# Will this change to a Trainium2 kernel pass its check?

The kernel runs 3 model parts in a row (qformer, siglip, santa) on the 8 cores of one Trainium2 chip. It is written with Tile and Bass and kept as a source tree under src/, which a build step joins into one file. The check builds it, runs it in the instruction-level simulator with the race detector on, and compares the outputs with a reference. The source before the change passes.

## The change

~~~diff
--- a/src/common/arena.py
+++ b/src/common/arena.py
@@ -2,7 +2,7 @@
 BF16, F32 = mybir.dt.bfloat16, mybir.dt.float32
 ZONES = {
     "const": 5120,
-    "vec": 23552,
+    "vec": 26624,
     "act": 21760,
     "a0": 22528,
     "a1": 22528,
--- a/src/common/exchange.py
+++ b/src/common/exchange.py
@@ -16,9 +16,9 @@
             form = {kind: pattern, "sizes": sizes}
             total += self.cc.remote_dma_broadcast_einops(dst, src, remote_sem=self.slots[name], **form)
         self.cc.wait_inc(self.slots[name], total, acquire=list(self.posts[name]))
-    def swap(self, name, sends, other=1):
+    def swap(self, name, sends):
         for arm in self.kit.tc.SwitchCoreId([mybir.EngineType.Pool], n=NODE):
-            route = self.route(arm.logical, arm.logical ^ other)
+            route = self.route(arm.logical, arm.logical ^ 1)
             for dst, src in sends:
                 self.cc.remote_dma(dst, src, remote_sem=self.slots[name], **route)
             total = len(sends) * engines(route)
--- a/src/common/matmul.py
+++ b/src/common/matmul.py
@@ -15,6 +15,13 @@
         rows = slice(base, base + in_.shape[0])
         ins = s.kit.pe.transpose(out, in_, s.kit.consts.eye[rows, rows])
     return s.mark("pe", ins)
+def columns(s, bank, pieces, out):
+    kit = s.kit
+    for col, first, row in pieces:
+        spot = kit.f32(bank)[first : first + row.shape[1], col : col + 1]
+        ins = kit.pe.matmul(spot, row, kit.consts.ones[:, 0:1], start=True, stop=True)
+    made = s.mark("pe", ins)
+    return copy(s, "dve", out[:, :], kit.f32(bank)[:, : out.shape[1]], [made])
 def add_col(s, engine, out, in_, col, after=(), scale=None):
     if engine == "act":
         return s.op("act", after, s.kit.act.activation, out, in_, ACT.Identity, bias=col)
--- a/src/common/mesh.py
+++ b/src/common/mesh.py
@@ -5,7 +5,7 @@
     **{f"qformer_w_{n}": (None, QUAD) for n in ("q", "k", "v", "cq", "ck", "cv", "up")},
     **{f"qformer_b_{n}": (QUAD,) for n in ("q", "k", "v", "cq", "ck", "cv", "up")},
     "qformer_w_down": (QUAD, None),
-    "qformer_mem": (("core_b", "hbm"), None),
+    "qformer_mem": ("hbm", None),
     **{f"siglip_w_{n}": (None, EIGHTH) for n in ("q", "k", "v")},
     **{f"siglip_b_{n}": (EIGHTH,) for n in ("q", "k", "v")},
     "siglip_w_up": (None, QUAD),
--- a/src/common/order.py
+++ b/src/common/order.py
@@ -1,7 +1,7 @@
 from contextlib import contextmanager
 ENGINES = ("pe", "act", "dve", "pool")
 RING = 8
-VECTORS = 5
+VECTORS = 4
 class Lines:
     def __init__(self, tc):
         names = [*ENGINES, *(f"load{k}" for k in range(RING)), *(f"vec{k}" for k in range(VECTORS))]
--- a/src/qformer/close.py
+++ b/src/qformer/close.py
@@ -35,7 +35,7 @@
         chain(s, out, pairs[:4], picked[:1] if picked else (), start=False, stop=False)
         marks.append(chain(s, out, pairs[4:], picked[1:] if picked else (), start=False))
     return marks
-def norm(s, plan, banks, turn_banks, projected, out, columns, fill=None, evacuate=None):
+def norm(s, plan, banks, turn_banks, projected, out, columns, fill=None):
     kit, stats = s.kit, plan.stats.view(2, 128)
     chunks = [rows.region(kit, bank) for bank in banks]
     root, _ = statistics(s, stats, chunks, c.EPS, [[m] for m in projected])
@@ -46,8 +46,6 @@
     ]
     if fill:
         fill()
-    if evacuate:
-        evacuate()
     marks = []
     for i, engine in enumerate(("dve", "act")):
         bank = kit.bf16(turn_banks[i])
@@ -55,7 +53,7 @@
         flipped = flips(s, [(spots[t], plan.xn[:, 3 * i + t :: K]) for t in range(3)], ready)
         for t in range(3):
             k = slice(3 * i + t, 3 * i + t + 1)
-            gain, bias = columns[:, 0, k], columns[:, 1, k]
+            gain, bias = columns[:, k], columns[:, slice(K + k.start, K + k.stop)]
             marks.append(affine_col(s, engine, out[:, 3 * i + t, :], spots[t], gain, bias, [flipped]))
     return marks
 
--- a/src/qformer/cross.py
+++ b/src/qformer/cross.py
@@ -8,8 +8,8 @@
     s.wait("pe", *normed)
     for at, cols in ((out[:, 0:128], A), (out[LOW, 128:256], B)):
         done = chain(s, at, [(plan.w_cq[:, t, cols], plan.x1T[:, t, :]) for t in range(c.TILES)])
-    a = add_col(s, "dve", plan.cq_a[:, :], out[:, 0:128], plan.b_cq[:, 0:1], [done], scale=c.SCALE)
-    return a, add_col(s, "dve", plan.cq_b[:, :], out[LOW, 128:256], plan.b_cq[LOW, 1:2], scale=c.SCALE)
+    a = add_col(s, "dve", plan.cq_a[:, :], out[:, 0:128], plan.cols_cross[:, 0:1], [done], scale=c.SCALE)
+    return a, add_col(s, "dve", plan.cq_b[:, :], out[LOW, 128:256], plan.cols_cross[LOW, 1:2], scale=c.SCALE)
 def head(plan, h):
     if h < 2:
         at = slice(h * 64, (h + 1) * 64)
--- a/src/qformer/layer.py
+++ b/src/qformer/layer.py
@@ -1,61 +1,78 @@
 from src.common.exchange import gather, scatter
 from src.common.matmul import preload, warm
 from src.common.order import section
-from src.qformer import close, cross, fold, mlp, selfattn, source
+from src.qformer import close, cross, fold, mlp, scalars, selfattn, source
 from src.siglip import config as after
 ROWS = "R p n -> S p R n"
 FIRST = (6, 1)
 def self_attention(kit, plan, wires):
     consts = kit.consts
     with section(kit, "self_attention") as s:
-        warm(s, 9, 7)
+        warm(s, 7, 7)
+        biased = scalars.self_attention(s, plan, 6)
+        for engine in ("act", "dve"):
+            s.wait(engine, biased)
+        warm(s, 2, 7)
         turned = selfattn.turn(s, plan)
         scores, v_0, v_1 = selfattn.project(s, plan, turned)
+        evacs = [source.turn(s, plan, 0, 2, "act")]
         exps, v_1 = selfattn.soften(s, plan, scores, v_1)
-        marks, turned, mixed = selfattn.mix(s, plan, exps, (v_0, v_1))
+        def fill(h):
+            if h == 0:
+                evacs.append(source.turn_rest(s, plan, 0, 3, "dve"))
+            if h == 2:
+                evacs.append(source.turn(s, plan, 1, 7, "dve"))
+        marks, _, mixed = selfattn.mix(s, plan, exps, (v_0, v_1), fill)
+        out = [evac() for evac in evacs]
+        later = [
+            source.turn(s, plan, 2, 4, "act"),
+            source.turn(s, plan, 3, 0, "dve"),
+            source.turn_rest(s, plan, 2, 5, "act"),
+        ]
+        out += [evac() for evac in later]
+        for mark, bank in zip(out, (2, 3, 7, 4, 0, 5)):
+            s.banks([mark], bank)
         s.keep(mixed, plan.mix1)
         s.banks([mixed[0]], 6)
         s.banks([mixed[1]], 1)
-        s.banks(turned, 4, 0, 5)
         s.keep([marks[2]], plan.xs, plan.x, plan.xqT, plan.xsT, plan.w_q, plan.w_k, plan.w_v)
         s.keep([marks[2]], plan.q_a, plan.q_b, plan.k_a, plan.k_b)
-        s.keep([marks[2]], plan.v, plan.p, plan.pT, plan.b_q, plan.b_k, plan.b_v)
-        s.banks([marks[2]], 2, 3, 7)
-        s.rest(*plan.soft.tensors, consts.eye, consts.zeros)
+        s.keep([marks[2]], plan.v, plan.p, plan.pT)
+        s.rest(plan.mem, plan.memT, plan.cols_self, *plan.soft.tensors, consts.eye, consts.zeros, consts.ones)
     wires.post("mix1", [gather(plan.all1[:, :, :], plan.mix1[:, :], ROWS)])
-def source_rows(kit, plan, wires):
-    with section(kit, "source_rows") as s:
-        out = [source.turn(s, plan, 0, 2, "act"), source.turn(s, plan, 1, 3, "dve")]
-        out.append(source.turn_rest(s, plan, 7, "act"))
+def source_keys(kit, plan, wires, stream):
+    with section(kit, "source_keys") as s:
         started = close.residual(s, FIRST, plan.b_o, plan.x)
-        s.op("pool", (), kit.pool.tensor_copy, plan.norm_a[:, :, :], plan.norm_a16[:, :, :])
-        s.keep(out, plan.memT, plan.mem)
-        for mark, bank in zip(out, (2, 3, 7)):
-            s.banks([mark], bank)
-        s.keep([started], plan.x, plan.b_o, kit.consts.eye, kit.consts.ones)
+        biased = scalars.source(s, plan, 3)
+        a = source.keys(s, plan, 2, [biased])
+        gate = s.gate(a)
+        normed = scalars.first_norm(s, plan, 7)
+        s.keep([a], plan.ck_a)
+        s.banks([a], 2)
+        s.banks([biased], 3)
+        s.banks([normed], 7)
+        s.keep([started], plan.x, plan.b_o, kit.consts.eye)
+        s.keep([normed], kit.consts.ones)
         s.banks([started], *FIRST)
-        s.rest(plan.norm_a, plan.norm_a16)
-    wires.swap("rows", [(plan.memT[:, 2:4, :, :], plan.memT[:, 0:2, :, :])], other=2)
+        s.rest(plan.memT, plan.w_ck, plan.cols_source)
+    stream.batch("vec1", gate)
+    wires.swap("keys a", source.swap(plan, "keys a"))
 def first_close(kit, plan, wires, stream):
     with section(kit, "first_pick") as s:
         picked = close.pick(s, plan, plan.all1)
-        gate = s.gate(picked[0])
         s.keep(picked, plan.mixT)
         s.rest(plan.all1)
-    stream.batch("vec1", gate)
     with section(kit, "first_close") as s:
+        paired = source.pair_weights(s, plan)
         projected = close.project(s, plan, FIRST, plan.mixT, plan.w_o)
+        gate = s.gate(projected[1])
         evac = []
         def fill():
-            evac.append(source.keys(s, plan, 2))
-            paired = source.pair_weights(s, plan)
             evac.append(source.third_head(s, plan, 4, paired))
-        normed = close.norm(s, plan, FIRST, (0, 3), projected, plan.x1T, plan.norm_a, fill, lambda: evac.append(evac[0]()))
-        keys = evac.pop()
-        gate = s.gate(keys)
-        s.keep([keys], plan.ck_a)
-        s.banks([keys], 2)
-        out = evac[1]()
+            evac.append(scalars.cross(s, plan, 7))
+        normed = close.norm(s, plan, FIRST, (0, 3), projected, plan.x1T, plan.cols_a, fill)
+        s.banks(evac[1:], 7)
+        out = evac[0]()
         s.keep(out[:1], plan.ck_b)
         s.keep(out[1:], plan.v_2)
         s.banks(out, 4)
@@ -63,10 +80,9 @@
         s.banks([normed[2]], 0)
         s.banks([normed[5]], 3)
         s.banks([normed[2], normed[5]], *FIRST)
-        s.rest(plan.mixT, plan.xn, plan.w_o, plan.w_ck, plan.w_cv, plan.w_2, plan.memT, plan.b_ck)
-        s.rest(plan.norm_a, *plan.stats.tensors, kit.consts.eye, kit.consts.power)
+        s.rest(plan.mixT, plan.xn, plan.w_o, plan.w_ck, plan.w_cv, plan.w_2, plan.memT, plan.cols_source)
+        s.rest(plan.cols_a, *plan.stats.tensors, kit.consts.eye, kit.consts.power, kit.consts.ones)
     stream.batch("vec2", gate)
-    wires.swap("keys a", source.swap(plan, "keys a"))
     wires.swap("keys b", source.swap(plan, "keys b"))
 SCORES = (4, 5, 6, 7, 0, 1)
 CROSS_MIX = (5, 6)
@@ -89,12 +105,11 @@
         s.keep([asked[1]], plan.cq_a, plan.cq_b)
         s.keep(exps, plan.cp, plan.soft.sm)
         s.keep([exps[1], tops[1]], plan.soft.nb)
-        s.rest(plan.x1T, plan.w_cq, plan.b_cq, plan.ck_a, plan.v_2, plan.w_cv, plan.memT, kit.consts.eye)
+        s.rest(plan.x1T, plan.w_cq, plan.cols_cross, plan.ck_a, plan.v_2, plan.w_cv, plan.memT, kit.consts.eye)
     wires.swap("values", source.swap(plan, "values"))
     return exps
 def cross_attention(kit, plan, wires, stream):
     with section(kit, "cross_attention") as s:
-        s.op("pool", (), kit.pool.tensor_copy, plan.norm_c[:, :, :], plan.norm_c16[:, :, :])
         scored = cross.scores(s, plan, SCORES, (2,), ())
         gate = s.gate(scored[1])
         exps = [cross.exponentials(s, plan, 1, SCORES, ())]
@@ -108,7 +123,7 @@
         third = cross.turn(s, plan, 2, 4, cross.spread(s, plan, 2, exps[1]))
         turned.append(third("dve"))
         marks.append(cross.mix(s, plan, CROSS_MIX, 2, turned[2]))
-        mixed = selfattn.finish_mix(s, CROSS_MIX, marks, plan.b_cv, plan.mix2)
+        mixed = selfattn.finish_mix(s, CROSS_MIX, marks, plan.cols_cross[:, 2:4], plan.mix2)
         preload(s, kit.ACT.Gelu_apprx_tanh)
         s.keep(mixed, plan.mix2)
         s.banks([mixed[0]], 5)
@@ -119,7 +134,7 @@
         s.banks([turned[2]], 4)
         s.keep([scored[1]], plan.cq_b, plan.ck_b)
         s.keep([marks[2]], plan.cv, plan.cpT)
-        s.rest(plan.cp, plan.b_cv, plan.norm_c, plan.norm_c16)
+        s.rest(plan.cp, plan.cols_cross)
         s.rest(*plan.soft.tensors, kit.consts.eye, kit.consts.zeros, kit.consts.spill)
     stream.batch("w_up", gate)
     wires.post("mix2", [gather(plan.all2[:, :, :], plan.mix2[:, :], ROWS)])
@@ -129,6 +144,7 @@
         close.residual_turned(s, rows, plan.b_co, plan.x1T)
         pack.turn(s, 2)
         mlp.start(s, plan, sums)
+        s.wait("pe", scalars.second_norm(s, plan, 3))
         warmed = warm(s, 7, 3)
         picked = close.pick(s, plan, plan.all2)
         gate = s.gate(picked[0])
@@ -140,7 +156,7 @@
         projected = close.project(s, plan, rows, plan.mixT, plan.w_co)
         gate = s.gate(projected[1])
         s.keep(projected, plan.w_co)
-        normed = close.norm(s, plan, rows, (2, 3), projected, plan.x2T, plan.norm_c, lambda: warm(s, 10, 5))
+        normed = close.norm(s, plan, rows, (2, 3), projected, plan.x2T, plan.cols_c, lambda: warm(s, 10, 5))
         hid = [mlp.up(s, plan, pack, 0, banks[0], normed), mlp.up(s, plan, pack, 1, banks[1])]
         mlp.residual(s, plan, sums)
         for m in range(2, 6):
@@ -155,7 +171,7 @@
         s.banks([out[1]], 7)
         s.banks([hid[5]], 5, 6, 0, 1, 3)
         s.rest(plan.x2T, plan.mixT, plan.xn, plan.w_up, plan.w_down, plan.hid)
-        s.rest(pack.cols, plan.norm_c, *plan.stats.tensors, consts.eye, consts.power, consts.eye4, consts.zeros, consts.spill)
+        s.rest(pack.cols, plan.cols_c, *plan.stats.tensors, consts.eye, consts.power, consts.eye4, consts.zeros, consts.spill)
         s.banks([hid[5]], 2)
     stream.batch("w_o a of siglip", gate)
     wires.post("parts", [scatter(plan.parts[:, :], plan.part[:, :], "R (S r) n -> S (R r) n")])
--- a/src/qformer/loads.py
+++ b/src/qformer/loads.py
@@ -1,38 +1,28 @@
-from src.common.stream import by_blocks, by_rows, column, row
+from src.common.stream import by_blocks, by_rows, row
 from src.qformer import config as c
 def early_vectors(kit, plan):
     ins = kit.ins
-    heads = lambda name, low=(0, 64): head_columns(getattr(plan, name), ins["qformer_" + name], low)
-    b_o = row(plan.b_o, ins["qformer_b_o"])
-    return [*heads("b_k", (0,)), *heads("b_q", (0,))], heads("b_v"), [*heads("b_ck"), b_o, *columns(ins, plan.norm_a16, "a")]
+    rows = lambda *names: [row(getattr(plan, name), ins["qformer_" + name]) for name in names]
+    return rows("b_k", "b_q", "b_v"), rows("b_o", "b_ck", "g_a", "b_a")
 def source(kit, plan):
     ins = kit.ins
     load = lambda order, name: order(name, getattr(plan, name), ins["qformer_" + name])
-    mem = ins["qformer_mem"]
     yield "x", plan.xs, [(plan.xs[:, :, :], ins["qformer_x"].rearrange("(i p) n -> p i n", p=128))]
     yield from (load(by_blocks, name) for name in ("w_k", "w_q", "w_v"))
-    yield by_rows("mem", plan.mem, mem)
+    yield load(by_blocks, "mem")
     yield load(by_blocks, "w_ck")
     yield "w_o", plan.w_o, mix_rows(plan.w_o, ins["qformer_w_o"])
     yield load(by_blocks, "w_cv")
     yield load(by_blocks, "w_cq")
-    cols = [part for name in ("b_cq", "b_cv") for part in head_columns(getattr(plan, name), ins["qformer_" + name])]
-    yield "vec1", None, cols
+    yield "vec1", None, [row(getattr(plan, name), ins["qformer_" + name]) for name in ("b_cq", "b_cv")]
     yield "w_co", plan.w_co, mix_rows(plan.w_co, ins["qformer_w_co"])
     yield load(by_blocks, "w_up")
     yield load(by_rows, "w_down")
 def late_vectors(kit, plan, pack):
     ins = kit.ins
     yield from pack.load_flat("b_up", ins["qformer_b_up"])
-    for name in ("b_co", "b_down", "g_m", "b_m"):
+    for name in ("b_co", "b_down", "g_m", "b_m", "g_c", "b_c"):
         yield row(getattr(plan, name), ins["qformer_" + name])
-    yield from columns(ins, plan.norm_c16, "c")
-def head_columns(tensor, src, low=(0, 64)):
-    third = [(tensor, tensor[h : h + 64, 1:2], src[128:192].unsqueeze(1)) for h in low]
-    return [(tensor, tensor[:, 0:1], src[0:128].unsqueeze(1)), *third]
-def columns(ins, tensor, name):
-    for i, kind in enumerate("gb"):
-        yield column(tensor, tensor[:, i, :], ins[f"qformer_{kind}_{name}"])
 def mix_rows(dst, src):
     grouped = src.rearrange("(g j) n -> j g n", j=c.COLS)
     pairs = src.rearrange("(j h r) n -> h r j n", h=2, r=c.COLS)
--- a/src/qformer/plan.py
+++ b/src/qformer/plan.py
@@ -28,8 +28,8 @@
             setattr(self, name, tensor)
         wide = {"cp": bf(128, c.HEADS, c.SOURCE), "cpT": bf(128, c.HEADS * 8, c.HALF)}
         self.cp, self.cpT = lay("act", wide, at=3 * c.DIM * 2).values()
-        self.mem = kit.place("mem", "a0", 0, [128, 2, c.SOURCE_DIM])
-        after = {"memT": bf(128, 4, c.SOURCE_TILES, 128), "w_2": bf(128, c.SOURCE_TILES, 128), "v_2": bf(128, c.OWN)}
+        self.mem = kit.place("mem", "a0", 0, [128, 4, c.SOURCE_DIM])
+        after = {"memT": bf(128, c.SOURCE_TILES, c.OWN), "w_2": bf(128, c.SOURCE_TILES, 128), "v_2": bf(128, c.OWN)}
         self.memT, self.w_2, self.v_2 = lay("a1", after).values()
         self.w_ck, self.w_cv, self.w_o, self.w_co = lay(
             "a2",
@@ -81,7 +81,6 @@
             setattr(self, name, tensor)
     def posts(self):
         return {
-            "rows": [self.memT[:, 2:4, :, :]],
             "keys a": [self.ck_a[:, 1, :]],
             "keys b": [self.ck_b[:, 1, :]],
             "values": [self.cv[:, 4:8, :]],
@@ -92,15 +91,14 @@
         }
     def vectors(self, kit):
         row = lambda n: ([1, n], BF16)
-        items = dict.fromkeys(("b_q", "b_k", "b_v", "b_cq", "b_ck", "b_cv"), ([128, 2], BF16))
-        items |= {name: row(c.DIM) for name in ("b_o", "b_co", "b_down")}
-        items |= dict.fromkeys(("norm_a16", "norm_c16"), ([128, 2, c.TILES], BF16))
-        items |= dict.fromkeys(("norm_a", "norm_c"), ([128, 2, c.TILES], F32))
+        items = {name: row(c.COLS) for name in ("b_q", "b_k", "b_v", "b_cq", "b_ck", "b_cv")}
+        items |= {name: row(c.DIM) for name in ("b_o", "b_co", "b_down", "g_a", "b_a", "g_c", "b_c")}
+        items |= {f"cols_{name}": ([128, n], F32) for name, n in (("self", 6), ("source", 2), ("a", 12), ("cross", 4), ("c", 12))}
         items |= dict.fromkeys(("g_m", "b_m"), ([32, c.DIM], BF16))
         at = 0
         for name, tensor in kit.line_up("vec", items, at).items():
             setattr(self, name, tensor)
-        at = 6 * 32 + 3 * 2 * c.DIM + 2 * 32 + 2 * 64 + 2 * 2 * c.DIM
+        at = 6 * 384 + 7 * 2 * c.DIM + 3 * 32 + 2 * 64 + 2 * 2 * c.DIM
         self.soft = Soft(kit, "qs", "vec", at, 128, 12)
         self.stats = Stats(kit, "qn", "vec", at + Soft.size(12), 128, 3)
         self.end = at + Soft.size(12) + Stats.size(3)
--- /dev/null
+++ b/src/qformer/scalars.py
@@ -0,0 +1,31 @@
+from src.common.matmul import columns
+from src.qformer import config as c
+def heads(*rows):
+    pieces = []
+    for i, row in enumerate(rows):
+        third = row[:, 128:192]
+        pieces += [(2 * i, 0, row[:, 0:128]), (2 * i + 1, 0, third), (2 * i + 1, 64, third)]
+    return pieces
+def norm(gain, bias):
+    return [(i * c.TILES + k, 0, row[:, k :: c.TILES]) for i, row in enumerate((gain, bias)) for k in range(c.TILES)]
+def self_attention(s, plan, bank):
+    done = columns(s, bank, heads(plan.b_q, plan.b_k, plan.b_v), plan.cols_self)
+    s.keep([done], plan.b_q, plan.b_k, plan.b_v)
+    return done
+def source(s, plan, bank):
+    done = columns(s, bank, heads(plan.b_ck), plan.cols_source)
+    s.keep([done], plan.b_ck)
+    return done
+def first_norm(s, plan, bank):
+    done = columns(s, bank, norm(plan.g_a, plan.b_a), plan.cols_a)
+    s.keep([done], plan.g_a, plan.b_a, plan.cols_a)
+    return done
+def cross(s, plan, bank):
+    done = columns(s, bank, heads(plan.b_cq, plan.b_cv), plan.cols_cross)
+    s.keep([done], plan.b_cq, plan.b_cv, plan.cols_cross)
+    return done
+def second_norm(s, plan, bank):
+    done = columns(s, bank, norm(plan.g_c, plan.b_c), plan.cols_c)
+    s.keep([done], plan.g_c, plan.b_c, plan.cols_c)
+    return done
+
--- a/src/qformer/selfattn.py
+++ b/src/qformer/selfattn.py
@@ -28,10 +28,10 @@
     xq, _ = pick(s, plan, turned)
     columns(q[:, 0:128], plan.w_q, A, plan.xqT, after=[xq])
     q_done = columns(q[LOW, 128:256], plan.w_q, B, plan.xqT)
-    k_a_out = add_col(s, "act", plan.k_a[:, :], k_a, plan.b_k[:, 0:1], [k_a_done])
-    k_b_out = add_col(s, "act", plan.k_b[:, :], k_b, plan.b_k[LOW, 1:2], [k_b_done])
-    add_col(s, "dve", plan.q_a[:, :], q[:, 0:128], plan.b_q[:, 0:1], [q_done], scale=c.SCALE)
-    q_out = add_col(s, "dve", plan.q_b[:, :], q[LOW, 128:256], plan.b_q[LOW, 1:2], scale=c.SCALE)
+    k_a_out = add_col(s, "act", plan.k_a[:, :], k_a, plan.cols_self[:, 2:3], [k_a_done])
+    k_b_out = add_col(s, "act", plan.k_b[:, :], k_b, plan.cols_self[LOW, 3:4], [k_b_done])
+    add_col(s, "dve", plan.q_a[:, :], q[:, 0:128], plan.cols_self[:, 0:1], [q_done], scale=c.SCALE)
+    q_out = add_col(s, "dve", plan.q_b[:, :], q[LOW, 128:256], plan.cols_self[LOW, 1:2], scale=c.SCALE)
     v = []
     for i in range(2):
         out = kit.f32(i)[:, 0:192]
@@ -53,21 +53,22 @@
     exps = [expo(s, soft, h, p[:, h, :], scores[h][0], [tops[h]]) for h in range(3)]
     v_out = copy(s, "act", plan.v[:, 1, :], v_1[0], [v_1[1]])
     return exps, v_out
-def mix(s, plan, exps, v_marks):
+def mix(s, plan, exps, v_marks, fill):
     kit, soft, p = s.kit, plan.soft, plan.p
-    banks, turned = (4, 0, 5), []
+    banks, engines, turned = (4, 0, 5), ("dve", "dve", "act"), []
     for h in range(3):
         done = inverse(s, soft, slice(h, h + 1), [exps[h]])
         shared = share(s, "dve", soft, h, p[:, h, :], [done])
         tiles = kit.bf16(banks[h])[:, 0:256]
         moves = [(tiles[:, kt * 128 : (kt + 1) * 128], p[:, h, kt * 128 : (kt + 1) * 128]) for kt in range(2)]
         flipped = flips(s, moves, [shared])
-        turned.append(("dve", plan.pT[:, 2 * h : 2 * h + 2, :].rearrange("p k n -> p (k n)"), tiles, [flipped]))
+        fill(h)
+        turned.append((engines[h], plan.pT[:, 2 * h : 2 * h + 2, :].rearrange("p k n -> p (k n)"), tiles, [flipped]))
         if h:
             turned[h - 1] = copy(s, *turned[h - 1])
     turned[2] = copy(s, *turned[2])
     marks = [mix_head(s, MIX, plan.v, plan.pT, 2, h, [turned[h], *v_marks]) for h in range(3)]
-    return marks, turned, finish_mix(s, MIX, marks, plan.b_v, plan.mix1)
+    return marks, turned, finish_mix(s, MIX, marks, plan.cols_self[:, 4:6], plan.mix1)
 MIX = (6, 1)
 def mix_head(s, banks, v, p_turned, tiles, h, after):
     low, high = slice(0, 64), slice(64, 128)
--- a/src/qformer/source.py
+++ b/src/qformer/source.py
@@ -2,28 +2,27 @@
 from src.qformer import config as c
 K = c.SOURCE_TILES
 LOW, HIGH = slice(0, 64), slice(64, 128)
-def turn(s, plan, m, bank, engine):
+def turn(s, plan, m, bank, engine, after=()):
     spots = s.kit.bf16(bank).rearrange("p (k n) -> p k n", k=8)
-    flipped = flips(s, [(spots[:, k, :], plan.mem[:, m, k::K]) for k in range(8)])
-    return copy(s, engine, plan.memT[:, m, 0:8, :], spots, [flipped])
-def turn_rest(s, plan, bank, engine):
-    spots = s.kit.bf16(bank)[:, : 6 * 128].rearrange("p (m k n) -> p m k n", m=2, k=3)
-    flipped = flips(s, [(spots[:, m, k, :], plan.mem[:, m, 8 + k :: K]) for m in range(2) for k in range(3)])
-    return copy(s, engine, plan.memT[:, 0:2, 8:11, :], spots, [flipped])
-def blocks(out):
-    return out.rearrange("p (m n) -> p m n", m=4)
-def keys(s, plan, bank):
+    flipped = flips(s, [(spots[:, k, :], plan.mem[:, m, k::K]) for k in range(8)], after)
+    return lambda: copy(s, engine, plan.memT[:, 0:8, m * 128 : (m + 1) * 128], spots, [flipped])
+def turn_rest(s, plan, m, bank, engine, after=()):
+    spots = s.kit.bf16(bank)[:, : 6 * 128].rearrange("p (k n) -> p k n", k=3)
+    moves = [(spots[:, k, i * 128 : (i + 1) * 128], plan.mem[:, m + i, 8 + k :: K]) for i in range(2) for k in range(3)]
+    flipped = flips(s, moves, after)
+    return lambda: copy(s, engine, plan.memT[:, 8:11, m * 128 : (m + 2) * 128], spots, [flipped])
+def keys(s, plan, bank, biased):
     out = s.kit.f32(bank)
-    done = chain(s, blocks(out), [(plan.w_ck[:, t, 0:128], plan.memT[:, :, t, :]) for t in range(K)])
-    return lambda: add_col(s, "act", plan.ck_a[:, 0, :], out, plan.b_ck[:, 0:1], [done])
+    done = chain(s, out, [(plan.w_ck[:, t, 0:128], plan.memT[:, t, :]) for t in range(K)])
+    return add_col(s, "dve", plan.ck_a[:, 0, :], out, plan.cols_source[:, 0:1], [done, *biased])
 def pair_weights(s, plan):
     pool = s.kit.pool
     s.op("pool", (), pool.tensor_copy, plan.w_2[:, :, 0:64], plan.w_ck[:, :, 128:192])
     return s.op("pool", (), pool.tensor_copy, plan.w_2[:, :, 64:128], plan.w_cv[:, :, 128:192])
 def third_head(s, plan, bank, paired):
     out = s.kit.f32(bank)
-    done = chain(s, blocks(out), [(plan.w_2[:, t, :], plan.memT[:, :, t, :]) for t in range(K)], [paired])
-    k_out = lambda: add_col(s, "act", plan.ck_b[:, 0, :], out[LOW, :], plan.b_ck[LOW, 1:2], [done])
+    done = chain(s, out, [(plan.w_2[:, t, :], plan.memT[:, t, :]) for t in range(K)], [paired])
+    k_out = lambda: add_col(s, "act", plan.ck_b[:, 0, :], out[LOW, :], plan.cols_source[LOW, 1:2], [done])
     return lambda: (k_out(), copy(s, "dve", plan.v_2[HIGH, :], out[HIGH, :], [done]))
 def turn_back(s, plan, bank):
     spots = s.kit.bf16(bank)[:, 0:256].rearrange("p (m n) -> p m n", m=4)
@@ -32,8 +31,8 @@
 def values(s, plan, m, bank, engine):
     out = s.kit.f32(bank)
     for i in range(2):
-        pairs = [(plan.memT[:, m + i, t, :], plan.w_cv[:, t, 0:128]) for t in range(K)]
-        done = chain(s, out[:, i * 128 : (i + 1) * 128], pairs)
+        at = slice((m + i) * 128, (m + i + 1) * 128)
+        done = chain(s, out[:, i * 128 : (i + 1) * 128], [(plan.memT[:, t, at], plan.w_cv[:, t, 0:128]) for t in range(K)])
     spots = out[:, 0:256].rearrange("p (i n) -> p i n", i=2)
     return lambda: copy(s, engine, plan.cv[:, m : m + 2, 0:128], spots, [done])
 def swap(plan, name):
--- a/src/schedule.py
+++ b/src/schedule.py
@@ -35,7 +35,7 @@
         start(kit, one, two, three)
         stream.batch("w_o")
         qformer.self_attention(kit, one, wires)
-        qformer.source_rows(kit, one, wires)
+        qformer.source_keys(kit, one, wires, stream)
         qformer.first_close(kit, one, wires, stream)
         qformer.cross_start(kit, one, wires)
         qformer.cross_attention(kit, one, wires, stream)
@@ -65,7 +65,7 @@
         zeros = kit.consts.fill(s)
         kit.read_half("dve")
         read = s.op("dve", (), kit.dve.memset, three.own32[:, ds(kit.half["dve"], 1)], 0.0)
-        for line, loads in zip(("vec0", "vec3", "vec4"), early_vectors(kit, one)):
+        for line, loads in zip(("vec0", "vec3"), early_vectors(kit, one)):
             small(s, line, "act", loads)
         built = kit.consts.build(s)
         s.keep([preload(s, kit.ACT.Exp, [zeros])], kit.consts.spill)
~~~

## Review

The diff drops the rows swap, reduces VECTORS from 5 to 4, and in src/schedule.py passes stream into source_keys, which issues the vec1 batch in src/qformer/layer.py. Where are vector lines, batches, gates and the wires slots set and used across src/?

~~~text
$ grep -rnE 'VECTORS|"vec[0-9]"|\.batch\(|wires\.|small\(|def gate|def rest|def keep|def banks|"rows"' src
src/schedule.py:36:        stream.batch("w_o")
src/schedule.py:44:        wires.close()
src/schedule.py:51:        wires.close()
src/schedule.py:58:        wires.close()
src/schedule.py:62:    return [*loads[:at], ("vec2", None, vectors), *loads[at:]]
src/schedule.py:68:        for line, loads in zip(("vec0", "vec3", "vec4"), early_vectors(kit, one)):
src/schedule.py:69:            small(s, line, "act", loads)
src/common/stream.py:30:def small(s, line, queue, loads):
src/common/order.py:4:VECTORS = 5
src/common/order.py:7:        names = [*ENGINES, *(f"load{k}" for k in range(RING)), *(f"vec{k}" for k in range(VECTORS))]
src/common/order.py:30:    def gate(self, *marks):
src/common/order.py:36:    def keep(self, marks, *tensors):
src/common/order.py:39:    def rest(self, *tensors):
src/common/order.py:41:    def banks(self, marks, *numbers):
src/qformer/layer.py:25:    wires.post("mix1", [gather(plan.all1[:, :, :], plan.mix1[:, :], ROWS)])
src/qformer/layer.py:38:    wires.swap("rows", [(plan.memT[:, 2:4, :, :], plan.memT[:, 0:2, :, :])], other=2)
src/qformer/layer.py:45:    stream.batch("vec1", gate)
src/qformer/layer.py:68:    stream.batch("vec2", gate)
src/qformer/layer.py:69:    wires.swap("keys a", source.swap(plan, "keys a"))
src/qformer/layer.py:70:    wires.swap("keys b", source.swap(plan, "keys b"))
src/qformer/layer.py:93:    wires.swap("values", source.swap(plan, "values"))
src/qformer/layer.py:124:    stream.batch("w_up", gate)
src/qformer/layer.py:125:    wires.post("mix2", [gather(plan.all2[:, :, :], plan.mix2[:, :], ROWS)])
src/qformer/layer.py:138:    stream.batch("w_v of siglip", gate)
src/qformer/layer.py:160:    stream.batch("w_o a of siglip", gate)
src/qformer/layer.py:161:    wires.post("parts", [scatter(plan.parts[:, :], plan.part[:, :], "R (S r) n -> S (R r) n")])
src/qformer/layer.py:174:    stream.batch("w_o b of siglip", gate)
src/qformer/layer.py:175:    wires.post("xn0", [gather(plan.all_xn0T[:, :, :], plan.xn0T[:, :], ROWS)])
src/qformer/layer.py:177:    wires.post("y0", [gather(plan.all_y0[:, :, :], plan.y0[:, :], "R (t r) n -> S (R r) t n", t=2)])
src/qformer/plan.py:84:            "rows": [self.memT[:, 2:4, :, :]],
src/qformer/loads.py:20:    yield "vec1", None, cols
src/santa/layer.py:25:    wires.post("qkv", [scatter(plan.received[:, :, :], plan.sent[:, :], "R (S b) n -> S b R n")])
src/santa/layer.py:39:    wires.post("mix", [gather(plan.all_mix[:, :, :], plan.mix[:, :], ROWS)])
src/santa/layer.py:48:    wires.to_first("y2", lambda rank: [(plan.all_y2[:, rank, :], plan.y2[:, :])])
src/santa/attention.py:13:def keep_keys(s, plan, turned, engine):
src/siglip/layer.py:28:    stream.batch("w_up of siglip", gate)
src/siglip/layer.py:30:    wires.post("mix3", [scatter(plan.all_a[:, :, :], plan.mix_a[:, :, :], "R p S n -> S p R n"), thin])
src/siglip/layer.py:43:    stream.batch("w_o of santa", gate)
src/siglip/layer.py:63:    wires.post("parts3", [scatter(plan.parts[:, :], plan.part[:, :], "R (S r) n -> S (R r) n")])
src/siglip/layer.py:79:    stream.batch("w_q of santa", gate)
(43 lines in all)
~~~

The grep shows batches at src/schedule.py:36 and src/qformer/layer.py:45, 68 and 124, among others, and gate, keep, rest and banks in src/common/order.py:30-41. What does each order method do with marks and lines?

~~~text
$ cat -n src/common/order.py | sed -n '1,80p'
1	from contextlib import contextmanager
2	ENGINES = ("pe", "act", "dve", "pool")
3	RING = 8
4	VECTORS = 5
5	class Lines:
6	    def __init__(self, tc):
7	        names = [*ENGINES, *(f"load{k}" for k in range(RING)), *(f"vec{k}" for k in range(VECTORS))]
8	        self.semaphores = {name: tc.alloc_semaphore(name) for name in names}
9	        self.gate, self.opened = tc.alloc_semaphore("gate"), 0
10	def whole(tensor):
11	    return tensor[tuple(slice(None) for _ in tensor.shape)]
12	class Section:
13	    def __init__(self, kit, lines, done):
14	        self.kit, self.lines, self.done = kit, lines, done
15	        self.count, self.reached = {}, {}
16	        self.engines = {"pe": kit.pe, "act": kit.act, "dve": kit.dve, "pool": kit.pool, "sp": kit.sp}
17	    def mark(self, line, ins, by=1):
18	        ins.then_inc(self.lines[line], by)
19	        self.count[line] = self.count.get(line, 0) + by
20	        return line, self.count[line]
21	    def wait(self, engine, *marks):
22	        for mark in marks:
23	            line, n = mark
24	            if self.reached.get((engine, line), 0) < n:
25	                self.engines[engine].wait_ge(self.lines[line], n)
26	                self.reached[engine, line] = n
27	    def op(self, engine, after, call, *args, **kwargs):
28	        self.wait(engine, *after)
29	        return self.mark(engine, call(*args, **kwargs))
30	    def gate(self, *marks):
31	        self.wait("pool", *marks)
32	        lines = self.kit.lines
33	        self.kit.pool.nop().then_inc(lines.gate, 1)
34	        lines.opened += 1
35	        return lines.opened
36	    def keep(self, marks, *tensors):
37	        for line, n in marks:
38	            self.done.setdefault((self.lines[line], n), []).extend(whole(t) for t in tensors)
39	    def rest(self, *tensors):
40	        self.keep([*self.count.items()], *tensors)
41	    def banks(self, marks, *numbers):
42	        self.keep(marks, *(self.kit.arena.banks[k] for k in numbers))
43	@contextmanager
44	def section(kit, name):
45	    done = {}
46	    with kit.tc.tile_critical(name=name, done=done):
47	        s = Section(kit, kit.lines.semaphores, done)
48	        yield s
49	        s.rest()
~~~

Alongside src/common/order.py, the same grep pointed to src/schedule.py:36-69. In which order are stream, wires and vectors issued, and where is wires.close called?

~~~text
$ cat -n src/schedule.py | sed -n '1,80p'
1	from concourse import mybir
2	from concourse.bass import ds
3	from src.common.arena import Arena
4	from src.common.consts import Consts
5	from src.common.exchange import Exchange
6	from src.common.kit import Kit
7	from src.common.matmul import preload
8	from src.common.order import section
9	from src.common.stream import Stream, small
10	from src.qformer import layer as qformer
11	from src.qformer.loads import early_vectors
12	from src.qformer.loads import late_vectors as qformer_vectors
13	from src.qformer.loads import source as qformer_source
14	from src.qformer.plan import Plan as QformerPlan
15	from src.santa import layer as santa
16	from src.santa.loads import late_vectors as santa_vectors
17	from src.santa.loads import source as santa_source
18	from src.santa.plan import Plan as SantaPlan
19	from src.santa.plan import constants as santa_constants
20	from src.siglip import layer as siglip
21	from src.siglip.loads import late_vectors as siglip_vectors
22	from src.siglip.loads import source as siglip_source
23	from src.siglip.plan import Plan as SiglipPlan
24	def run(tc, ins, outs):
25	    with tc.nc.sbuf_tensor("slab", [128, Arena.total()], mybir.dt.uint8):
26	        kit = Kit(tc, ins, outs, tc.nc.sbuf_base - Arena.total())
27	        kit.consts = Consts(kit)
28	        one = QformerPlan(kit)
29	        two = SiglipPlan(kit, one.end)
30	        three = SantaPlan(kit, two.end)
31	        loads = [*qformer_source(kit, one), *siglip_source(kit, two), *santa_source(kit, three)]
32	        vectors = [*qformer_vectors(kit, one, two.pack), *siglip_vectors(kit, two), *santa_vectors(kit, three)]
33	        stream = Stream(kit, between(loads, vectors, "w_co"))
34	        wires = Exchange(kit, one.posts())
35	        start(kit, one, two, three)
36	        stream.batch("w_o")
37	        qformer.self_attention(kit, one, wires)
38	        qformer.source_rows(kit, one, wires)
39	        qformer.first_close(kit, one, wires, stream)
40	        qformer.cross_start(kit, one, wires)
41	        qformer.cross_attention(kit, one, wires, stream)
42	        qformer.feed_forward(kit, one, wires, stream, two.pack)
43	        qformer.hand_over(kit, one, wires, stream)
44	        wires.close()
45	        wires = Exchange(kit, two.posts(one))
46	        qformer.rows_out(kit, one, wires)
47	        siglip.attend(kit, two, wires, stream, one.all_xn0T)
48	        siglip.feed_forward(kit, two, wires, stream, one.all_y0)
49	        qformer.output(kit, one)
50	        siglip.hand_over(kit, two, wires, stream, three)
51	        wires.close()
52	        wires = Exchange(kit, three.posts(two))
53	        siglip.rows_out(kit, two, wires)
54	        santa.columns(kit, three, wires, two.all_xn3T)
55	        santa.attend(kit, three, wires)
56	        siglip.output(kit, two)
57	        santa.finish(kit, three, wires, two.x2_cols)
58	        wires.close()
59	        santa.output(kit, three)
60	def between(loads, vectors, name):
61	    at = [load[0] for load in loads].index(name) + 1
62	    return [*loads[:at], ("vec2", None, vectors), *loads[at:]]
63	def start(kit, one, two, three):
64	    with section(kit, "start") as s:
65	        zeros = kit.consts.fill(s)
66	        kit.read_half("dve")
67	        read = s.op("dve", (), kit.dve.memset, three.own32[:, ds(kit.half["dve"], 1)], 0.0)
68	        for line, loads in zip(("vec0", "vec3", "vec4"), early_vectors(kit, one)):
69	            small(s, line, "act", loads)
70	        built = kit.consts.build(s)
71	        s.keep([preload(s, kit.ACT.Exp, [zeros])], kit.consts.spill)
72	        two.pack.clear(s)
73	        blank = s.op("pool", [built], kit.pool.memset, three.all_y2[:, :, :], 0.0)
74	        s.keep([blank], three.all_y2)
75	        s.wait("pool", read)
76	        santa_constants(s, three)
~~~

schedule.py:34-44 shows one Exchange for the first part, built at 34 and closed at 44; order.py:30-42 shows gate waits on pool and keep maps a line count to whole tensors. The moved keys a swap lands in plan.ck_a: where is it placed, and where are mem and memT?

~~~text
$ cat -n src/qformer/plan.py | sed -n '1,80p'
1	from src.common.arena import BF16, F32
2	from src.common.norm import Stats
3	from src.common.softmax import Soft
4	from src.qformer import config as c
5	class Plan:
6	    def __init__(self, kit):
7	        bf = lambda *shape: (list(shape), BF16)
8	        lay = kit.line_up
9	        for name, tensor in lay(
10	            "act",
11	            {
12	                "xs": bf(128, 2, c.DIM),
13	                "x": bf(128, c.DIM),
14	                "xqT": bf(128, c.TILES, c.HALF),
15	                "w_q": bf(128, c.TILES, c.COLS),
16	                "w_k": bf(128, c.TILES, c.COLS),
17	                "w_v": bf(128, c.TILES, c.COLS),
18	                "xsT": bf(128, c.TILES, c.POSITIONS),
19	                "q_a": bf(128, c.HALF),
20	                "q_b": bf(64, c.HALF),
21	                "k_a": bf(128, c.POSITIONS),
22	                "k_b": bf(64, c.POSITIONS),
23	                "v": bf(128, 2, c.COLS),
24	                "p": bf(128, c.HEADS, c.POSITIONS),
25	                "pT": bf(128, c.HEADS * 2, c.HALF),
26	            },
27	        ).items():
28	            setattr(self, name, tensor)
29	        wide = {"cp": bf(128, c.HEADS, c.SOURCE), "cpT": bf(128, c.HEADS * 8, c.HALF)}
30	        self.cp, self.cpT = lay("act", wide, at=3 * c.DIM * 2).values()
31	        self.mem = kit.place("mem", "a0", 0, [128, 2, c.SOURCE_DIM])
32	        after = {"memT": bf(128, 4, c.SOURCE_TILES, 128), "w_2": bf(128, c.SOURCE_TILES, 128), "v_2": bf(128, c.OWN)}
33	        self.memT, self.w_2, self.v_2 = lay("a1", after).values()
34	        self.w_ck, self.w_cv, self.w_o, self.w_co = lay(
35	            "a2",
36	            {
37	                "w_ck": bf(128, c.SOURCE_TILES, c.COLS),
38	                "w_cv": bf(128, c.SOURCE_TILES, c.COLS),
39	                "w_o": bf(128, c.TILES, c.DIM),
40	                "w_co": bf(128, c.TILES, c.DIM),
41	            },
42	        ).values()
43	        self.w_up, self.w_down = lay("a3", {"w_up": bf(128, c.TILES, c.HIDDEN), "w_down": bf(128, c.TILES, c.DIM)}).values()
44	        self.ck_a, self.ck_b, self.cv = lay(
45	            "kv", {"ck_a": bf(128, 2, c.OWN), "ck_b": bf(64, 2, c.OWN), "cv": bf(128, 8, c.COLS)}
46	        ).values()
47	        self.w_cq, self.mixT, self.xn, self.x1T, self.x2T, self.hid, self.cq_a, self.cq_b = lay(
48	            "row",
49	            {
50	                "w_cq": bf(128, c.TILES, c.COLS),
51	                "mixT": bf(128, c.TILES, c.HALF),
52	                "xn": bf(128, c.DIM),
53	                "x1T": bf(128, c.TILES, c.HALF),
54	                "x2T": bf(128, c.TILES, c.HALF),
55	                "hid": bf(128, c.TILES, c.HALF),
56	                "cq_a": bf(128, c.HALF),
57	                "cq_b": bf(64, c.HALF),
58	            },
59	        ).values()
60	        self.rows, self.wide = lay("act", {"rows0": ([32, c.DIM], F32), "wide0": bf(32, c.NEXT)}, at=12288).values()
61	        self.wire(kit)
62	        self.vectors(kit)
63	    def wire(self, kit):
64	        bf = lambda *shape: (list(shape), BF16)
65	        placed = kit.line_up(
66	            "wire",
67	            {
68	                "mix1": bf(128, c.COLS),
69	                "all1": bf(128, 8, c.COLS),
70	                "mix2": bf(128, c.COLS),
71	                "all2": bf(128, 8, c.COLS),
72	                "part": bf(128, c.DIM),
73	                "parts": bf(128, c.DIM),
74	                "xn0T": bf(128, 32 * c.NEXT // 128),
75	                "all_xn0T": bf(128, 8, 32 * c.NEXT // 128),
76	                "y0": bf(32, c.DIM),
77	                "all_y0": bf(128, 2, c.DIM),
78	            },
79	        )
80	        for name, tensor in placed.items():
~~~

The diff edits swap in src/common/exchange.py, and schedule.py:34 builds it from posts. How does a swap signal and order a remote write, and what do swap and post wait for?

~~~text
$ cat -n src/common/exchange.py | sed -n '1,70p'
1	from concourse import mybir
2	from concourse.libnrt import PhysicalAddress, get_dma_mask_from_physical, logical_to_physical_core_id
3	from src.common.mesh import CORES
4	GROUP = [list(range(CORES))]
5	NODE = 128
6	class Exchange:
7	    def __init__(self, kit, posts):
8	        self.kit, self.posts = kit, posts
9	        shared = [ap for aps in posts.values() for ap in aps]
10	        self.context = kit.tc.collective(replica_groups=GROUP, shared_outs=shared, sems=len(posts))
11	        self.cc = self.context.__enter__()
12	        self.slots = dict(zip(posts, self.cc.sems, strict=True))
13	    def post(self, name, sends):
14	        total = 0
15	        for kind, dst, src, pattern, sizes in sends:
16	            form = {kind: pattern, "sizes": sizes}
17	            total += self.cc.remote_dma_broadcast_einops(dst, src, remote_sem=self.slots[name], **form)
18	        self.cc.wait_inc(self.slots[name], total, acquire=list(self.posts[name]))
19	    def swap(self, name, sends, other=1):
20	        for arm in self.kit.tc.SwitchCoreId([mybir.EngineType.Pool], n=NODE):
21	            route = self.route(arm.logical, arm.logical ^ other)
22	            for dst, src in sends:
23	                self.cc.remote_dma(dst, src, remote_sem=self.slots[name], **route)
24	            total = len(sends) * engines(route)
25	        self.cc.wait_inc(self.slots[name], total, acquire=list(self.posts[name]))
26	    def to_first(self, name, sends):
27	        slot = self.slots[name]
28	        for arm in self.kit.tc.SwitchCoreId([mybir.EngineType.Pool], n=NODE):
29	            rank = arm.logical % CORES
30	            for dst, src in sends(rank):
31	                self.cc.remote_dma(dst, src, remote_sem=slot, **self.route(arm.logical, arm.logical - rank))
32	            if rank == 0:
33	                total = sum(len(sends(r)) * engines(self.route(r, 0)) for r in range(CORES))
34	                self.cc.wait_inc(slot, total, acquire=list(self.posts[name]))
35	    @staticmethod
36	    def route(here, there):
37	        source, target = logical_to_physical_core_id(here), logical_to_physical_core_id(there)
38	        address = PhysicalAddress.from_phys(target)
39	        mask = get_dma_mask_from_physical(source, target)
40	        return {"pid": address.pnc, "routing_id": address.rid, "dma_engine_mask": mask}
41	    def close(self):
42	        self.context.__exit__(None, None, None)
43	def engines(route):
44	    return bin(route["dma_engine_mask"]).count("1")
45	def gather(dst, src, pattern, **sizes):
46	    return "repeat", dst, src, pattern, sizes
47	def scatter(dst, src, pattern, **sizes):
48	    return "rearrange", dst, src, pattern, sizes
~~~

The first grep pointed to small at src/common/stream.py:30, and the diff moves the vec1 batch ahead into source_keys. How do batches, gates and the ring order the loads, and at which name does the batch with the vec1 rows stop?

~~~text
$ cat -n src/common/stream.py | sed -n '1,80p'
1	from src.common.order import RING, section
2	class Stream:
3	    def __init__(self, kit, loads):
4	        self.kit, self.todo, self.turn = kit, list(loads), 0
5	    def batch(self, until, gate=None):
6	        kit = self.kit
7	        with section(kit, "stream") as s:
8	            if gate is not None:
9	                kit.sp.wait_ge(kit.lines.gate, gate)
10	            name, vectors = None, {}
11	            while name != until:
12	                name, tensor, parts = self.todo.pop(0)
13	                if name.startswith("vec"):
14	                    vectors.setdefault(name, []).extend(t for t, _, _ in parts)
15	                    for _, dst, src in parts:
16	                        s.mark(name, kit.sp.dma_start(dst, src), 16)
17	                    continue
18	                marks = []
19	                for dst, src in parts:
20	                    line = f"load{self.turn % RING}"
21	                    self.turn += 1
22	                    if s.count.get(line):
23	                        s.wait("sp", (line, s.count[line]))
24	                    marks.append(s.mark(line, kit.sp.dma_start(dst, src), 16))
25	                s.keep(marks, tensor)
26	            for line, tensors in vectors.items():
27	                s.keep([(line, s.count[line])], *unique(tensors))
28	def unique(tensors):
29	    return {id(tensor): tensor for tensor in tensors}.values()
30	def small(s, line, queue, loads):
31	    for _, dst, src in loads:
32	        mark = s.mark(line, s.engines[queue].dma_start(dst, src), 16)
33	    s.keep([mark], *unique(tensor for tensor, _, _ in loads))
34	def by_rows(name, tensor, src):
35	    return name, tensor, [(tensor[:, :, :], src.rearrange("(k p) n -> p k n", p=128))]
36	def by_blocks(name, tensor, src):
37	    return name, tensor, [(tensor[:, :, :], src.rearrange("(p k) n -> p k n", p=128))]
38	def column(tensor, dst, src):
39	    return tensor, dst, src.rearrange("(p k) -> p k", p=128)
40	def row(tensor, src, at=0):
41	    rows, n = tensor.shape[0], src.shape[0]
42	    src = src.unsqueeze(0)
43	    return tensor, tensor[:, at : at + n], src if rows == 1 else src.to_broadcast([rows, n])
~~~

The stream stops at vec1 by name, swap waits with acquire of its post, and mem and memT lie apart in a0 and a1. The new scalars use bank 6 without a PE wait in the section's code. What first writes bank 6, 2, 3 or 7 again in selfattn?

~~~text
$ cat -n src/qformer/selfattn.py | sed -n '1,80p'
1	from concourse.bass import ds
2	from src.common.matmul import add_col, chain, copy, flips
3	from src.common.softmax import expo, inverse, peak, share
4	from src.qformer import config as c
5	K = c.TILES
6	A, B = slice(0, 128), slice(128, 192)
7	LOW = slice(0, 64)
8	def turn(s, plan):
9	    marks = []
10	    for bank in (0, 1):
11	        tiles = s.kit.bf16(bank)[:, : 3 * 256]
12	        spots = tiles.rearrange("p (k i n) -> p k i n", k=3, i=2)
13	        flipped = flips(s, [(spots[:, k, i, :], plan.xs[:, i, 3 * bank + k :: K]) for k in range(3) for i in range(2)])
14	        out = plan.xsT[:, 3 * bank : 3 * bank + 3, :].rearrange("p k n -> p (k n)")
15	        marks.append(copy(s, "dve", out, tiles, [flipped]))
16	    return marks
17	def pick(s, plan, turned):
18	    half = s.kit.half["dve"]
19	    xq = copy(s, "dve", plan.xqT[:, :, :], plan.xsT[:, :, ds(half * c.HALF, c.HALF)], turned)
20	    return xq, copy(s, "dve", plan.x[:, :], plan.xs[:, ds(half, 1), :].squeeze(1))
21	def project(s, plan, turned):
22	    kit = s.kit
23	    q, k_a, k_b = kit.f32(2), kit.f32(3)[:, 0:256], kit.f32(4)[LOW, 0:256]
24	    def columns(out, w, cols, x, **more):
25	        return chain(s, out, [(w[:, t, cols], x[:, t, :]) for t in range(K)], **more)
26	    k_a_done = columns(k_a, plan.w_k, A, plan.xsT, each=[turned[0]] * 3 + [turned[1]] * 3)
27	    k_b_done = columns(k_b, plan.w_k, B, plan.xsT)
28	    xq, _ = pick(s, plan, turned)
29	    columns(q[:, 0:128], plan.w_q, A, plan.xqT, after=[xq])
30	    q_done = columns(q[LOW, 128:256], plan.w_q, B, plan.xqT)
31	    k_a_out = add_col(s, "act", plan.k_a[:, :], k_a, plan.b_k[:, 0:1], [k_a_done])
32	    k_b_out = add_col(s, "act", plan.k_b[:, :], k_b, plan.b_k[LOW, 1:2], [k_b_done])
33	    add_col(s, "dve", plan.q_a[:, :], q[:, 0:128], plan.b_q[:, 0:1], [q_done], scale=c.SCALE)
34	    q_out = add_col(s, "dve", plan.q_b[:, :], q[LOW, 128:256], plan.b_q[LOW, 1:2], scale=c.SCALE)
35	    v = []
36	    for i in range(2):
37	        out = kit.f32(i)[:, 0:192]
38	        done = chain(s, out, [(plan.xsT[:, t, i * 128 : (i + 1) * 128], plan.w_v[:, t, :]) for t in range(K)])
39	        v.append((out, done))
40	        if i == 0:
41	            scores = score(s, plan, q_out, k_a_out, k_b_out)
42	    v_0 = copy(s, "dve", plan.v[:, 0, :], v[0][0], [v[0][1]])
43	    return scores, v_0, v[1]
44	def score(s, plan, q, k_a, k_b):
45	    out = [s.kit.f32(bank)[:, 0:256] for bank in (5, 6, 7)]
46	    parts = (slice(0, 64), slice(64, 128))
47	    marks = [chain(s, out[h], [(plan.q_a[at, :], plan.k_a[at, :])], [q, k_a]) for h, at in enumerate(parts)]
48	    marks.append(chain(s, out[2], [(plan.q_b[:, :], plan.k_b[:, :])], [k_b]))
49	    return [*zip(out, marks)]
50	def soften(s, plan, scores, v_1):
51	    soft, p = plan.soft, plan.p
52	    tops = [peak(s, soft, slice(h, h + 1), scores[h][0], [scores[h][1]]) for h in range(3)]
53	    exps = [expo(s, soft, h, p[:, h, :], scores[h][0], [tops[h]]) for h in range(3)]
54	    v_out = copy(s, "act", plan.v[:, 1, :], v_1[0], [v_1[1]])
55	    return exps, v_out
56	def mix(s, plan, exps, v_marks):
57	    kit, soft, p = s.kit, plan.soft, plan.p
58	    banks, turned = (4, 0, 5), []
59	    for h in range(3):
60	        done = inverse(s, soft, slice(h, h + 1), [exps[h]])
61	        shared = share(s, "dve", soft, h, p[:, h, :], [done])
62	        tiles = kit.bf16(banks[h])[:, 0:256]
63	        moves = [(tiles[:, kt * 128 : (kt + 1) * 128], p[:, h, kt * 128 : (kt + 1) * 128]) for kt in range(2)]
64	        flipped = flips(s, moves, [shared])
65	        turned.append(("dve", plan.pT[:, 2 * h : 2 * h + 2, :].rearrange("p k n -> p (k n)"), tiles, [flipped]))
66	        if h:
67	            turned[h - 1] = copy(s, *turned[h - 1])
68	    turned[2] = copy(s, *turned[2])
69	    marks = [mix_head(s, MIX, plan.v, plan.pT, 2, h, [turned[h], *v_marks]) for h in range(3)]
70	    return marks, turned, finish_mix(s, MIX, marks, plan.b_v, plan.mix1)
71	MIX = (6, 1)
72	def mix_head(s, banks, v, p_turned, tiles, h, after):
73	    low, high = slice(0, 64), slice(64, 128)
74	    first, second = s.kit.f32(banks[0]), s.kit.f32(banks[1])
75	    whole = [(first[(low, high)[h], 0:128], slice(0, 128))] if h < 2 else [(second[low, 0:64], low), (second[high, 0:64], high)]
76	    s.wait("pe", *after)
77	    for spot, positions in whole:
78	        done = chain(s, spot, [(v[:, t, h * 64 : (h + 1) * 64], p_turned[:, tiles * h + t, positions]) for t in range(tiles)])
79	    return done
80	def finish_mix(s, banks, marks, bias, out):
~~~

selfattn.py:47 first rewrites bank 6 after a PE wait on q_out, a later dve mark than biased; its waits for q and k_a also order banks 2 and 3, and the waits in lines 48 and 60-69 order banks 7, 4, 0 and 5. Does second_start in layer.py hold and release ones and bank 3?

~~~text
$ cat -n src/qformer/layer.py | sed -n '84,163p'
84	        s.banks(out[1:], 1)
85	        s.banks([asked[1]], 2)
86	        s.banks([third], 3)
87	        s.banks(exps[1:], 4, 5)
88	        s.banks(tops[1:], 6, 7)
89	        s.keep([asked[1]], plan.cq_a, plan.cq_b)
90	        s.keep(exps, plan.cp, plan.soft.sm)
91	        s.keep([exps[1], tops[1]], plan.soft.nb)
92	        s.rest(plan.x1T, plan.w_cq, plan.b_cq, plan.ck_a, plan.v_2, plan.w_cv, plan.memT, kit.consts.eye)
93	    wires.swap("values", source.swap(plan, "values"))
94	    return exps
95	def cross_attention(kit, plan, wires, stream):
96	    with section(kit, "cross_attention") as s:
97	        s.op("pool", (), kit.pool.tensor_copy, plan.norm_c[:, :, :], plan.norm_c16[:, :, :])
98	        scored = cross.scores(s, plan, SCORES, (2,), ())
99	        gate = s.gate(scored[1])
100	        exps = [cross.exponentials(s, plan, 1, SCORES, ())]
101	        first = cross.turn(s, plan, 0, 2, cross.spread(s, plan, 0, ()))
102	        tops = cross.peaks(s, plan, 2, SCORES, scored)
103	        turned = [first("act")]
104	        exps.append(cross.exponentials(s, plan, 2, SCORES, [tops]))
105	        second = cross.turn(s, plan, 1, 3, cross.spread(s, plan, 1, exps[0]))
106	        turned.append(second("dve"))
107	        marks = [cross.mix(s, plan, CROSS_MIX, h, turned[h]) for h in range(2)]
108	        third = cross.turn(s, plan, 2, 4, cross.spread(s, plan, 2, exps[1]))
109	        turned.append(third("dve"))
110	        marks.append(cross.mix(s, plan, CROSS_MIX, 2, turned[2]))
111	        mixed = selfattn.finish_mix(s, CROSS_MIX, marks, plan.b_cv, plan.mix2)
112	        preload(s, kit.ACT.Gelu_apprx_tanh)
113	        s.keep(mixed, plan.mix2)
114	        s.banks([mixed[0]], 5)
115	        s.banks([mixed[1]], 6)
116	        s.banks([exps[1][1]], 0, 1, 7)
117	        s.banks([turned[0]], 2)
118	        s.banks([turned[1]], 3)
119	        s.banks([turned[2]], 4)
120	        s.keep([scored[1]], plan.cq_b, plan.ck_b)
121	        s.keep([marks[2]], plan.cv, plan.cpT)
122	        s.rest(plan.cp, plan.b_cv, plan.norm_c, plan.norm_c16)
123	        s.rest(*plan.soft.tensors, kit.consts.eye, kit.consts.zeros, kit.consts.spill)
124	    stream.batch("w_up", gate)
125	    wires.post("mix2", [gather(plan.all2[:, :, :], plan.mix2[:, :], ROWS)])
126	def feed_forward(kit, plan, wires, stream, pack):
127	    consts, rows, sums, banks = kit.consts, (0, 1), (4, 7), (5, 6, 0, 1, 2, 3)
128	    with section(kit, "second_start") as s:
129	        close.residual_turned(s, rows, plan.b_co, plan.x1T)
130	        pack.turn(s, 2)
131	        mlp.start(s, plan, sums)
132	        warmed = warm(s, 7, 3)
133	        picked = close.pick(s, plan, plan.all2)
134	        gate = s.gate(picked[0])
135	        s.keep(picked, plan.mixT, plan.all2)
136	        s.banks([warmed], *rows, *sums, 3)
137	        s.rest(plan.x1T, plan.b_co, plan.b_down, consts.ones, consts.eye, consts.ones4, consts.zeros)
138	    stream.batch("w_v of siglip", gate)
139	    with section(kit, "feed_forward") as s:
140	        projected = close.project(s, plan, rows, plan.mixT, plan.w_co)
141	        gate = s.gate(projected[1])
142	        s.keep(projected, plan.w_co)
143	        normed = close.norm(s, plan, rows, (2, 3), projected, plan.x2T, plan.norm_c, lambda: warm(s, 10, 5))
144	        hid = [mlp.up(s, plan, pack, 0, banks[0], normed), mlp.up(s, plan, pack, 1, banks[1])]
145	        mlp.residual(s, plan, sums)
146	        for m in range(2, 6):
147	            hid.append(mlp.up(s, plan, pack, m, banks[m]))
148	            mlp.down(s, plan, m - 2, sums, hid[m - 2])
149	        mlp.down(s, plan, 4, sums, hid[4])
150	        summed = mlp.down(s, plan, 5, sums, hid[5])
151	        out = mlp.finish(s, plan, sums, summed)
152	        preload(s, kit.ACT.Exp)
153	        s.keep(out, plan.part)
154	        s.banks([out[0]], 4)
155	        s.banks([out[1]], 7)
156	        s.banks([hid[5]], 5, 6, 0, 1, 3)
157	        s.rest(plan.x2T, plan.mixT, plan.xn, plan.w_up, plan.w_down, plan.hid)
158	        s.rest(pack.cols, plan.norm_c, *plan.stats.tensors, consts.eye, consts.power, consts.eye4, consts.zeros, consts.spill)
159	        s.banks([hid[5]], 2)
160	    stream.batch("w_o a of siglip", gate)
161	    wires.post("parts", [scatter(plan.parts[:, :], plan.part[:, :], "R (S r) n -> S (R r) n")])
162	def hand_over(kit, plan, wires, stream):
163	    consts = kit.consts
~~~

layer.py:132-137 keeps bank 3 at warmed and already releases ones in second_start, and second_norm in the diff keeps cols_c at the dve copy's mark. The vec part grows by 8288 bytes per plan.py:92-106 against 3072 in the zone. How do arena offsets, sizes and zone bounds fit?

~~~text
$ grep -rnE '"vec"|^ +"[a-z0-9]+": [0-9]+,|def |assert|ZONES|align|ceil|end = |\bat = |Soft\.size|Stats\.size|\+ 31|// 32|hbm|core_b|QUAD =|EIGHTH =|^[A-Z_]+(, [A-Z_]+)* = ' src/common
src/common/norm.py:4:ALU = mybir.AluOpType
src/common/norm.py:5:ACT = mybir.ActivationFunctionType
src/common/norm.py:7:    def __init__(self, kit, name, zone, at, rows, chunks):
src/common/norm.py:12:    def size(chunks):
src/common/norm.py:13:        return (24 * chunks + 31) // 32 * 32 + 128
src/common/norm.py:14:    def view(self, chunks, rows):
src/common/norm.py:18:    def __init__(self, st, mv, ve, rs, nm):
src/common/norm.py:20:def statistics(s, stats, chunks, eps, after):
src/common/norm.py:25:def finish_statistics(s, stats, eps, seen):
src/common/norm.py:31:def shift(s, stats, root):
src/common/norm.py:33:def normalize(s, engine, stats, out, in_, after):
src/common/norm.py:39:def turn_wide(s, stats, root, wide, parts, bank, out):
src/common/kit.py:8:    def __init__(self, tc, ins, outs, slab):
src/common/kit.py:18:    def read_half(self, engine):
src/common/mesh.py:1:QUAD = ("core_a", "core_b")
src/common/mesh.py:2:EIGHTH = ("core_a", "core_b", "hbm")
src/common/mesh.py:3:CORES = 8
src/common/mesh.py:4:SHARDS = {
src/common/mesh.py:8:    "qformer_mem": (("core_b", "hbm"), None),
src/common/arena.py:3:ZONES = {
src/common/arena.py:4:    "const": 5120,
src/common/arena.py:5:    "vec": 23552,
src/common/arena.py:6:    "act": 21760,
src/common/arena.py:7:    "a0": 22528,
src/common/arena.py:8:    "a1": 22528,
src/common/arena.py:9:    "a2": 26880,
src/common/arena.py:10:    "a3": 18432,
src/common/arena.py:11:    "a4": 9216,
src/common/arena.py:12:    "kv": 7168,
src/common/arena.py:13:    "row": 11264,
src/common/arena.py:14:    "wire": 33792,
src/common/arena.py:15:    "out": 4096,
src/common/arena.py:18:    def __init__(self, nc, slab):
src/common/arena.py:19:        self.nc, self.base, self.at = nc, slab, {}
src/common/arena.py:21:        for name, size in ZONES.items():
src/common/arena.py:27:    def total():
src/common/arena.py:28:        return sum(ZONES.values())
src/common/arena.py:29:    def place(self, name, zone, at, shape, dtype=BF16):
src/common/arena.py:34:        assert at % 32 == 0 and at + need <= size, (name, zone, at, need, size)
src/common/arena.py:36:    def line_up(self, zone, items, at=0):
(118 lines in all)
~~~

arena.py:34 refuses a placement past its zone end, and mesh.py:1-2 puts core_a and core_b in QUAD and hbm last in EIGHTH; the later plans were outside that folder. Which vec tensors do the later plans line up, from which offset, and what shape has ones?

~~~text
$ grep -rnE '"vec"|\.end\b|\bend\b|ones.*\[|"ones|items|\bat = |def size|(31|32) *//|need =|^(DIM|COLS|NEXT|TILES|HIDDEN|SOURCE|OWN|WIDE|PARTS)[A-Z_]* =' src
src/schedule.py:29:        two = SiglipPlan(kit, one.end)
src/schedule.py:30:        three = SantaPlan(kit, two.end)
src/schedule.py:61:    at = [load[0] for load in loads].index(name) + 1
src/common/norm.py:12:    def size(chunks):
src/common/kit.py:11:        self.ins = {name: ap[tuple(slice(None) for _ in ap.shape)] for name, ap in ins.items()}
src/common/arena.py:5:    "vec": 23552,
src/common/arena.py:19:        self.nc, self.base, self.at = nc, slab, {}
src/common/arena.py:21:        for name, size in ZONES.items():
src/common/arena.py:31:        need = mybir.dt.size(dtype)
src/common/arena.py:36:    def line_up(self, zone, items, at=0):
src/common/arena.py:38:        for name, (shape, dtype) in items.items():
src/common/arena.py:40:            need = mybir.dt.size(dtype)
src/common/stream.py:13:                if name.startswith("vec"):
src/common/stream.py:26:            for line, tensors in vectors.items():
src/common/order.py:40:        self.keep([*self.count.items()], *tensors)
src/common/rows.py:9:        mark = chain(s, region(s.kit, bank), [(ones[:, :128], bias[:, at])], stop=False)
src/common/consts.py:7:        at = kit.line_up(
src/common/consts.py:12:                "ones": row,
src/common/consts.py:13:                "ones4": row,
src/common/consts.py:29:        s.op("dve", (), dve.memset, self.ones[:, :], 1.0)
src/common/consts.py:30:        s.op("dve", (), dve.memset, self.ones4[:, :], 0.25)
src/common/vectors.py:6:        for vector, count in rows.items():
src/common/vectors.py:10:        self.rows = kit.place(f"{name}_rows", "vec", at, [n, 128])
src/common/vectors.py:11:        self.cols = kit.place(f"{name}_cols", "vec", at + 256, [128, n], F32)
src/common/vectors.py:13:    def size(rows):
src/common/softmax.py:12:    def size(n):
src/qformer/cross.py:15:        at = slice(h * 64, (h + 1) * 64)
src/qformer/cross.py:27:    kit, nb, at = s.kit, plan.soft.nb, 4 * h
src/qformer/cross.py:41:    kit, sm, at = s.kit, plan.soft.sm, 4 * h
src/qformer/config.py:1:DIM = 768
src/qformer/config.py:2:TILES = DIM // 128
src/qformer/config.py:3:NEXT = DIM + 384
src/qformer/config.py:8:COLS = HEAD * HEADS
src/qformer/config.py:9:SOURCE = 1024
src/qformer/config.py:10:OWN = 512
src/qformer/config.py:11:SOURCE_DIM = 1408
src/qformer/config.py:12:SOURCE_TILES = SOURCE_DIM // 128
src/qformer/config.py:13:HIDDEN = 768
src/qformer/close.py:27:            at = slice(q * 64, (q + 1) * 64)
src/qformer/plan.py:27:        ).items():
(78 lines in all)
~~~

The listing was cut before the later plans and did not show their vec offsets; consts.py:12 gives ones the row shape, used as such in rows.py:9. Which size sums and end values in the three plans decide the highest vec byte?

~~~text
$ grep -rnE '"vec"|\b(at|end) = .*[+*]|\bend\b.*[=]|size\(rows|return .*(32|128|256)|at \+=|Pack\(|Vectors\(|Soft\(|Stats\(|items = |items \|=' src
src/schedule.py:61:    at = [load[0] for load in loads].index(name) + 1
src/common/norm.py:13:        return (24 * chunks + 31) // 32 * 32 + 128
src/common/norm.py:45:        at += width
src/common/arena.py:5:    "vec": 23552,
src/common/arena.py:43:            at += (need + 31) // 32 * 32
src/common/stream.py:13:                if name.startswith("vec"):
src/common/stream.py:35:    return name, tensor, [(tensor[:, :, :], src.rearrange("(k p) n -> p k n", p=128))]
src/common/stream.py:37:    return name, tensor, [(tensor[:, :, :], src.rearrange("(p k) n -> p k n", p=128))]
src/common/stream.py:39:    return tensor, dst, src.rearrange("(p k) -> p k", p=128)
src/common/rows.py:6:    return kit.f32(bank)[:rows, :CHUNK]
src/common/rows.py:17:    return [chain(s, region(kit, bank, 32), [(kit.consts.fold[:, :], parts[:, at])]) for bank, at in zip(banks, chunks)]
src/common/vectors.py:10:        self.rows = kit.place(f"{name}_rows", "vec", at, [n, 128])
src/common/vectors.py:11:        self.cols = kit.place(f"{name}_cols", "vec", at + 256, [128, n], F32)
src/common/vectors.py:13:    def size(rows):
src/common/vectors.py:14:        return 256 + (4 * rows + 31) // 32 * 32
src/common/softmax.py:13:        return (4 * n + 31) // 32 * 32 * 3
src/qformer/cross.py:12:    return a, add_col(s, "dve", plan.cq_b[:, :], out[LOW, 128:256], plan.b_cq[LOW, 1:2], scale=c.SCALE)
src/qformer/cross.py:15:        at = slice(h * 64, (h + 1) * 64)
src/qformer/cross.py:27:    kit, nb, at = s.kit, plan.soft.nb, 4 * h
src/qformer/cross.py:41:    kit, sm, at = s.kit, plan.soft.sm, 4 * h
src/qformer/source.py:22:    return s.op("pool", (), pool.tensor_copy, plan.w_2[:, :, 64:128], plan.w_cv[:, :, 128:192])
src/qformer/source.py:31:    return copy(s, "act", plan.cv[:, 0:4, 128:192], spots, [flipped])
src/qformer/source.py:38:    return lambda: copy(s, engine, plan.cv[:, m : m + 2, 0:128], spots, [done])
src/qformer/close.py:27:            at = slice(q * 64, (q + 1) * 64)
src/qformer/plan.py:95:        items = dict.fromkeys(("b_q", "b_k", "b_v", "b_cq", "b_ck", "b_cv"), ([128, 2], BF16))
src/qformer/plan.py:96:        items |= {name: row(c.DIM) for name in ("b_o", "b_co", "b_down")}
src/qformer/plan.py:97:        items |= dict.fromkeys(("norm_a16", "norm_c16"), ([128, 2, c.TILES], BF16))
src/qformer/plan.py:98:        items |= dict.fromkeys(("norm_a", "norm_c"), ([128, 2, c.TILES], F32))
src/qformer/plan.py:99:        items |= dict.fromkeys(("g_m", "b_m"), ([32, c.DIM], BF16))
src/qformer/plan.py:101:        for name, tensor in kit.line_up("vec", items, at).items():
src/qformer/plan.py:103:        at = 6 * 32 + 3 * 2 * c.DIM + 2 * 32 + 2 * 64 + 2 * 2 * c.DIM
src/qformer/plan.py:104:        self.soft = Soft(kit, "qs", "vec", at, 128, 12)
src/qformer/plan.py:105:        self.stats = Stats(kit, "qn", "vec", at + Soft.size(12), 128, 3)
src/qformer/plan.py:106:        self.end = at + Soft.size(12) + Stats.size(3)
src/qformer/loads.py:32:    return [(tensor, tensor[:, 0:1], src[0:128].unsqueeze(1)), *third]
src/santa/plan.py:32:        self.b, self.b_o, self.norm16, self.norm, self.own, self.own32 = lay("vec", rows, vec_at).values()
src/santa/plan.py:33:        self.soft = Soft(kit, "sa", "vec", vec_at + 2048, 128, 2)
src/santa/attention.py:38:    return [kit.f32((5, 6)[m // 4])[m % 4 * 32 : m % 4 * 32 + 32, : c.KEYS] for m in range(6)]
src/build.py:148:            end = old if isinstance(old, int) else col + len(old.encode())
src/siglip/config.py:22:    return min(128, HIDDEN - m * 128)
(51 lines in all)
~~~

With the diff's offset of 16352, those lines give plan.py one.end as 16352 + 192 + 224 = 16768 and Santa's soft at vec_at + 2048, but not siglip's sum, so that bound stays open. The dropped post makes len(posts) one smaller in exchange.py:10; how does the collective pick, clear and reuse its semaphores across close?

~~~text
$ grep -rnE 'def collective|def wait_inc|num_sems|sems: int|sems=|_sems\b|collective_sem|sem_pool|free_sem|class .*Collective|collective.*barrier|barrier.*collective|shared_outs' lib/concourse
(library or docs, not printed)
~~~

The grep pointed to lists of monotonic semaphores in lib/concourse/bass.py:1708-1737 that grow and are kept, but did not show the order across close, so that question stays open. Do the build and the run bear out that the remaining open points, the vec bound and semaphore reuse, are harmless?

## Verdict

1. The change loads 512 memory rows per core, drops the rows swap, sends keys a before first_pick, and makes bias columns by matmul.
2. Values: memT went from two own plus two swapped blocks to four own; mesh.py:1-2 and config.py:9-10 fit 1024 rows as two 512-row halves. Row order is the same for keys and values. The strided row columns equal the old (p k) load in stream.py:39.
3. Bank 6: columns writes it and dve copies it; score (selfattn.py:47) writes it after PE waits for q_out, a later dve mark. Closed.
4. Banks 2, 3, 7: q and k_a are read before score's waits; fill(2) follows shared, which follows the third exponential. Banks 4, 0, 5: mix_head waits for every pT copy (selfattn.py:69). Closed.
5. Stream: vec1 stops by name after w_cv and w_cq (stream.py:11-17), and is issued before first_close, which uses w_cv and the vec1 rows; its gate waits for keys on pool. No cycle is seen. Semaphores vec0 to vec3 cover the users.
6. second_start already releases ones (layer.py:137), and bank 3 at a PE mark after the dve copy.
7. Open: one.end is now 16352 + 192 + 224 = 16768, but siglip's vec sum was not read; arena.py:34 would refuse an overflow. Also open: with one post fewer, how slots are reused across Exchange.close, which an entry barrier likely orders. Both likely hold, so the kernel likely passes.

Forecast: passes.

## The check

~~~text
tile_stack_qformer_siglip_santa.py: 40 modules, 1819 lines
Relative error of output 0 in the simulator: 4.841e-03
Relative error of output 1 in the simulator: 5.892e-03
Relative error of output 2 in the simulator: 6.663e-03
1 passed
~~~

## What the pass rests on

The changed kernel passed. In second_start the diff makes PE wait for second_norm's dve copy of bank 3 before warm(s, 7, 3). Which bank does warm write, and in what order of parameters, and with what mark?

~~~text
$ grep -rnE '.*' src/common/matmul.py
1:from concourse import mybir
2:ALU = mybir.AluOpType
3:ACT = mybir.ActivationFunctionType
4:def chain(s, out, pairs, after=(), start=True, stop=True, each=None):
5:    s.wait("pe", *after)
6:    last = len(pairs) - 1
7:    for i, (lhs_t, rhs) in enumerate(pairs):
8:        if each:
9:            s.wait("pe", each[i])
10:        ins = s.kit.pe.matmul(out, lhs_t, rhs, start=start and i == 0, stop=stop and i == last)
11:    return s.mark("pe", ins)
12:def flips(s, moves, after=(), base=0):
13:    s.wait("pe", *after)
14:    for out, in_ in moves:
15:        rows = slice(base, base + in_.shape[0])
16:        ins = s.kit.pe.transpose(out, in_, s.kit.consts.eye[rows, rows])
17:    return s.mark("pe", ins)
18:def columns(s, bank, pieces, out):
19:    kit = s.kit
20:    for col, first, row in pieces:
21:        spot = kit.f32(bank)[first : first + row.shape[1], col : col + 1]
22:        ins = kit.pe.matmul(spot, row, kit.consts.ones[:, 0:1], start=True, stop=True)
23:    made = s.mark("pe", ins)
24:    return copy(s, "dve", out[:, :], kit.f32(bank)[:, : out.shape[1]], [made])
25:def add_col(s, engine, out, in_, col, after=(), scale=None):
26:    if engine == "act":
27:        return s.op("act", after, s.kit.act.activation, out, in_, ACT.Identity, bias=col)
28:    call = s.engines[engine].tensor_scalar
29:    if scale is None:
30:        return s.op(engine, after, call, out, in_, col, None, ALU.add)
31:    return s.op(engine, after, call, out, in_, col, scale, ALU.add, ALU.mult)
32:def preload(s, func, after=()):
33:    spill = s.kit.consts.spill[:, :]
34:    return s.op("act", after, s.kit.act.activation, spill, s.kit.consts.zeros[:, 0:1], func)
35:def warm(s, n, bank):
36:    kit = s.kit
37:    for _ in range(n):
38:        ins = kit.pe.matmul(kit.f32(bank), kit.consts.zeros[:, :128], kit.consts.zeros[:, :], start=True, stop=True)
39:    return s.mark("pe", ins)
40:def affine_col(s, engine, out, in_, gain, bias, after=()):
(49 lines in all)
~~~

The grep shows at matmul.py:35-39 that warm(s, n, bank) writes the whole of kit.f32(bank) and that columns returns the dve copy's mark at line 24, so warm(s, 7, 3) overwrites bank 3. Does the run report the dve copy and this write as unordered once the PE wait on that copy is gone?

The PE wait on the mark of second_norm orders the dve copy of bank 3 into cols_c before warm(s, 7, 3) writes zeros over the whole of that bank. The copy waits only for the last column matmul, and nothing read between these two calls makes PE wait for dve. Both accesses lie in one section, second_start, so Tile adds no order through bank 3. Without the wait the seven warm matmuls may overwrite the columns while dve reads them, and the race detector should report the PE write against the dve read.

~~~diff
--- a/src/qformer/layer.py
+++ b/src/qformer/layer.py
@@ -144,7 +144,7 @@
         close.residual_turned(s, rows, plan.b_co, plan.x1T)
         pack.turn(s, 2)
         mlp.start(s, plan, sums)
-        s.wait("pe", scalars.second_norm(s, plan, 3))
+        scalars.second_norm(s, plan, 3)
         warmed = warm(s, 7, 3)
         picked = close.pick(s, plan, plan.all2)
         gate = s.gate(picked[0])
~~~

The build should succeed and the run should stop with a PsumBankConflict in PSUM bank 3 between the PE write of warm (matmul.py:38) and the dve read of the copy made in columns (matmul.py:24), in second_start.

~~~text
tile_stack_qformer_siglip_santa.py: 40 modules, 1819 lines
E   concourse.bass_interp.WorkerRaceCondition: Worker process crashed during simulation: 1 (exit code 1), 2 (exit code 1), 3 (exit code 1), 4 (exit code 1), 5 (exit code 1), 6 (exit code 1), 7 (exit code 1), 8 (exit code 1)
E   Worker 1 raised bass_rust.PsumBankConflict: PSUM bank conflict (core 0): DVE READ(bank3) and the earlier PE WRITE(bank3) both use PSUM bank 3, partitions 0-31, and nothing orders them: the earlier instruction is PE instruction #344 and engine DVE is only synchronized with PE instructions through #343. Two engines may not access one 2048-byte PSUM bank within the same 32-partition quadrant at the same time, reads included and whether or not their bytes overlap (here partitions 0-127 on PE and 0-127 on DVE): the bank is one single-ported RAM per partition and the hardware does not arbitrate. On trn2 the NEFF runs to completion and NRT reports TRAINIUM_NC_ERROR_TYPE_PSUM_COLLISION (NRT_EXEC_COMPLETED_WITH_ERR, code 1004), a colliding read can return corrupted data and a colliding Activation or DVE write is mostly dropped; measured for every pairing of a PE write, an Activation read or write and a DVE read or write in one block, clean across quadrants and across banks. Order the two with a semaphore wait, or put them on different banks. (neuron-cc's scheduler fences such pairs, in a 
E   Prior Instruction I-1375 :  PE Matmult out=[dt.float32@bank3_set:[[512, 128], [1, 512]]] in=[dt.bfloat16@timed_kernel/zeros_102_set:[[512, 128], [1, 512]], dt.bfloat16@timed_kernel/zeros_102_set:[[512, 128], [1, 128]]] start_tensor_calc=True stop_tensor_calc=True tile_size=(128, 128) tile_position=(0, 0)  layer=timed_kernel
E   Current Instruction I-1374 : DVE TensorCopy wait:S[pe]>=80 out=[dt.float32@timed_kernel/cols_c_170_set:[[12, 128], [1, 12]]] in=[dt.float32@bank3_set:[[512, 128], [1, 12]]]  update:S[dve]++1 layer=timed_kernel
E   Prior WRITE AP: PhysicalAccessPattern(ap=[[512, 128], [1, 512]], offset=0, dtype=dt.float32, dynamic_ap_info=None, memref='bank3', memsetref='bank3_set', shape_register=None, bass_ap=None)
E   Current READ AP: PhysicalAccessPattern(ap=[[512, 128], [1, 12]], offset=0, dtype=dt.float32, dynamic_ap_info=None, memref='bank3', memsetref='bank3_set', shape_register=None, bass_ap=None)
E   Prior Instruction Traceback:
E     File "test_sim_stack_qformer_siglip_santa.py", line 1161, in test_tile_stack_qformer_siglip_santa
E       _rtest()
E     File "test_sim_stack_qformer_siglip_santa.py", line 867, in test_tile_stack_qformer_siglip_santa
E       _ret = tile_stack_qformer_siglip_santa_kernel(tc, ins, outs)
E     File "src/main.py:6, in tile_stack_qformer_siglip_santa_kernel
E       schedule__run(tc, ins, outs)
E     File "src/schedule.py:42, in schedule__run
E       qformer_layer__feed_forward(kit, one, wires, stream, two.pack)
E     File "src/qformer/layer.py:148, in qformer_layer__feed_forward
E       warmed = common_matmul__warm(s, 7, 3)
E     File "src/common/matmul.py:38, in common_matmul__warm
E       ins = kit.pe.matmul(kit.f32(bank), kit.consts.zeros[:, :128], kit.consts.zeros[:, :], start=True, stop=True)
E   Current Instruction Traceback:
E     File "test_sim_stack_qformer_siglip_santa.py", line 1161, in test_tile_stack_qformer_siglip_santa
E       _rtest()
E     File "test_sim_stack_qformer_siglip_santa.py", line 867, in test_tile_stack_qformer_siglip_santa
E       _ret = tile_stack_qformer_siglip_santa_kernel(tc, ins, outs)
E     File "src/main.py:6, in tile_stack_qformer_siglip_santa_kernel
E       schedule__run(tc, ins, outs)
E     File "src/schedule.py:42, in schedule__run
E       qformer_layer__feed_forward(kit, one, wires, stream, two.pack)
E     File "src/qformer/layer.py:147, in qformer_layer__feed_forward
E       qformer_scalars__second_norm(s, plan, 3)
E     File "src/qformer/scalars.py:28, in qformer_scalars__second_norm
E       done = common_matmul__columns(s, bank, qformer_scalars__norm(plan.g_c, plan.b_c), plan.cols_c)
E     File "src/common/matmul.py:24, in common_matmul__columns
E       return common_matmul__copy(s, "dve", out[:, :], kit.f32(bank)[:, : out.shape[1]], [made])
E     File "src/common/matmul.py:49, in common_matmul__copy
E       return s.op(engine, after, s.engines[engine].tensor_copy, out, in_)
E     File "src/common/order.py:29, in op
E       return self.mark(engine, call(*args, **kwargs))
E   (The other workers' errors are in this exception's `raised`, and on stderr.)
1 failed
~~~

## Why

The changed kernel passed. In second_start, columns (src/common/matmul.py:18-24) writes bank 3 by PE matmuls and dve copies the result into cols_c; warm(s, 7, 3) then writes the whole bank. In the version that passed, PE waits for the copy's mark between them. With that wait removed, worker 1 raised PsumBankConflict for the dve read and warm's write in bank 3, which bears this step out. The runs do not isolate the other banks, the earlier keys a swap or the semaphores across Exchange.close. In second_start, warm's write to bank 3 failed when nothing ordered it with the dve copy's read of that bank, and held when PE waited for the copy's mark or, before the change, when there was no such copy.

Read before the verdict: src/common/order.py:1-80, src/schedule.py:1-80, src/qformer/plan.py:1-80, src/common/exchange.py:1-70, src/common/stream.py:1-80, src/qformer/selfattn.py:1-80, src/qformer/layer.py:84-163.
